# Will this change to a Trainium2 kernel pass its check?

The kernel runs 3 model parts in a row (loftr, wavlm, wan) on the 8 cores of one Trainium2 chip. It is written with Tile and Bass and kept as a source tree under src/, which a build step joins into one file. The check builds it, runs it in the instruction-level simulator with the race detector on, and compares the outputs with a reference. The source before the change passes.

## The change

~~~diff
--- a/src/common/matmul.py
+++ b/src/common/matmul.py
@@ -13,7 +13,7 @@
                 wait(t, k)
             ins = nc.tensor.matmul(
                 bank[:, t * n : (t + 1) * n],
-                lhsT=w[:, k, (first + t) * 128 : (first + t + 1) * 128],
+                lhsT=(w(k) if callable(w) else w[:, k, :])[:, (first + t) * 128 : (first + t + 1) * 128],
                 rhs=x(k) if callable(x) else x[:, k, :],
                 start=False,
                 stop=last and k == ks[-1],
--- a/src/common/norms.py
+++ b/src/common/norms.py
@@ -26,11 +26,21 @@
     h.act.then(h.nc.scalar.activation(out, x, ACT.Ln, bias=eps, scale=scale))
     return h.act.up(h.nc.scalar.activation(out, out, ACT.Exp, bias=factor, scale=-0.5))
 def gain_and_bias(h, *, x, out, gain, bias, kt, chunks=()):
-    h.dve.wait(h.dve, h.dve.n)
+    nc, act, dve = h.nc, h.act, h.dve
+    have = dve.n
+    act.wait(dve, have)
+    dve.wait(dve, have)
     for k in range(kt):
         dst = chunks[k // 3][:, k % 3, :] if chunks else out[:, k, :]
-        ins = h.nc.vector.tensor_scalar(dst, x[:, k, :], gain[:, k : k + 1], bias[:, k : k + 1], ALU.mult, ALU.add)
+        g, b = gain[:, k : k + 1], bias[:, k : k + 1]
+        if k % 3 == 2:
+            act.up(nc.scalar.activation(dst, x[:, k, :], ACT.Identity, bias=b, scale=g))
+        else:
+            ins = nc.vector.tensor_scalar(dst, x[:, k, :], g, b, ALU.mult, ALU.add)
+        if k % 3 == 1:
+            dve.up(ins)
         if chunks and k % 3 == 2:
-            h.dve.holds(chunks[k // 3], at=h.dve.up(ins))
-    return h.dve.n if chunks else h.dve.up(ins)
+            dve.holds(chunks[k // 3], at=dve.n)
+            act.holds(chunks[k // 3], at=act.n)
+    return [(dve, dve.n), (act, act.n)]
 
--- /dev/null
+++ b/src/common/warm.py
@@ -0,0 +1,6 @@
+def warm(h, k, bank, count):
+    rhs = k["ident"][:, :].unsqueeze(1).to_broadcast([128, 4, 128])
+    for _ in range(count):
+        ins = h.nc.tensor.matmul(bank[:, :], lhsT=k["ident"][:, :], rhs=rhs, start=True, stop=True)
+    return h.pe.up(ins)
+
--- a/src/loftr/attend.py
+++ b/src/loftr/attend.py
@@ -2,8 +2,9 @@
 from src.loftr.config import HEADS, KT, N, NA, PAIRS
 ALU, ACT = mybir.AluOpType, mybir.ActivationFunctionType
 BF16 = mybir.dt.bfloat16
-def inside(h, k, t):
+def inside(h, k, t, q):
     nc, pe, dve = h.nc, h.pe, h.dve
+    pe.wait(dve, q)
     mask = k["causal"][:, :].unsqueeze(1).to_broadcast([N, 6, N])
     for part in range(2):
         bank = h.bank[4 + part]
--- a/src/loftr/close.py
+++ b/src/loftr/close.py
@@ -21,7 +21,8 @@
     return norms.gain_and_bias(h, x=t["l_n"], out=t["l_h"], gain=k["vecs"][:, G_M : G_M + KT], bias=k["vecs"][:, B_M : B_M + KT], kt=KT)
 def feed_forward(h, k, t, have):
     nc, pe, act, dve = h.nc, h.pe, h.act, h.dve
-    pe.wait(dve, have)
+    for lane, count in have:
+        pe.wait(lane, count)
     hid = []
     for part in range(2):
         bank = h.bank[6 + part]
--- a/src/loftr/front.py
+++ b/src/loftr/front.py
@@ -61,33 +61,34 @@
         x = e[rows, :].rearrange("p (k n) -> p k n", **shape)
         ins = nc.vector.scalar_tensor_tensor(out, z, 1.0, x, ALU.add, ALU.max)
     return dve.up(ins)
-def project(h, s, k, t, have):
+def _weights(h, s, name):
+    def wait(tile, kk):
+        if tile == 0 and kk in (0, KT // 2):
+            h.pe.wait(*s.at["l", name, kk // (KT // 2)])
+    return wait
+def keys_values(h, s, k, t, have):
     nc, pe, act, dve = h.nc, h.pe, h.act, h.dve
     hT = t["l_h"]
-    pe.wait(dve, have)
+    for lane, count in have:
+        pe.wait(lane, count)
     pe.wait(s.small, s.small.n)
-    def weights(name):
-        def wait(tile, kk):
-            if tile == 0 and kk in (0, KT // 2):
-                pe.wait(*s.at["l", name, kk // (KT // 2)])
-        return wait
     matmul.bias_cols(nc, h.bank[3][:, 0:480], t["l_bias"][0:6, 1, :], k["pick80"], 6, N)
-    keys = pe.up(matmul.weight_cols(nc, h.bank[3], t["l_wk"], hT, range(KT), 6, N, wait=weights("k")))
-    ins = matmul.token_rows(nc, h.bank[4:6], hT, t["l_wv"], t["l_bv"], k["ones"], KT, N, 384, wait=weights("v"))
-    vals = pe.up(ins)
-    matmul.bias_cols(nc, h.bank[6][:, 0:480], t["l_bias"][0:6, 0, :], k["pick80"], 6, N)
-    qs = pe.up(matmul.weight_cols(nc, h.bank[6], t["l_wq"], hT, range(KT), 6, N, wait=weights("q")))
+    keys = pe.up(matmul.weight_cols(nc, h.bank[3], t["l_wk"], hT, range(KT), 6, N, wait=_weights(h, s, "k")))
+    vals = pe.up(matmul.token_rows(nc, h.bank[4:6], hT, t["l_wv"], t["l_bv"], k["ones"], KT, N, 384, wait=_weights(h, s, "v")))
     kT = feature_map(h, h.bank[3], keys, t["l_e1"], [(slice(0, 128), t["l_kT"][:, :, :])])
     act.wait(pe, vals)
     for part in range(2):
         src = h.bank[4 + part][0:N, 0:384].rearrange("p (a b) -> p a b", b=64)
         ins = nc.scalar.copy(t["l_v1"][:, part * 6 : part * 6 + 6, 0:64], src)
-    v1 = act.up(ins)
-    qbd = feature_map(
+    return kT, act.up(ins)
+def queries(h, k, t):
+    nc, pe = h.nc, h.pe
+    matmul.bias_cols(nc, h.bank[6][:, 0:480], t["l_bias"][0:6, 0, :], k["pick80"], 6, N)
+    qs = pe.up(matmul.weight_cols(nc, h.bank[6], t["l_wq"], t["l_h"], range(KT), 6, N))
+    return feature_map(
         h, h.bank[6], qs, t["l_e2"],
         [(slice(0, 64), t["l_qbd"][0:64, :, 0, :]), (slice(64, 128), t["l_qbd"][64:128, :, 1, :])],
     )
-    return kT, v1, qbd
 def states(h, k, t, kT, v1):
     nc, pe, act, dve = h.nc, h.pe, h.act, h.dve
     pe.wait(dve, kT)
--- a/src/loftr/layer.py
+++ b/src/loftr/layer.py
@@ -1,4 +1,5 @@
 from src.common import consts, vectors
+from src.common.warm import warm
 from src.common.lanes import GELU, LN_EXP
 from src.loftr import attend, close, front
 def _names(t, *names):
@@ -24,24 +25,28 @@
         h.pe.wait(h.pool, picks)
         h.act.wait(h.pool, zeroed)
         h.dve.wait(h.pool, zeroed)
-        kT, v1, qbd = front.project(h, s, k, t, have)
+        kT, v1 = front.keys_values(h, s, k, t, have)
         front.states(h, k, t, kT, v1)
-        h.pe.holds(*_names(t, "xrow", "kT", "knat", "v1", "h", "wk", "wv", "wq", "bias", "bv", "vrows"), *h.bank)
+        used = [*h.bank[0:6], h.bank[7]]
+        h.pe.holds(*_names(t, "xrow", "kT", "knat", "v1", "h", "wk", "wv", "bias", "bv", "vrows"), *used)
         h.pe.holds(*(k[n] for n in ("ident", "ones", "pick80")))
-        h.dve.holds(*_names(t, "xT", "c", "sq", "rs", "n", "h", "kT", "e1", "e2", "qbd", "v1", "send"), *h.bank)
+        h.dve.holds(*_names(t, "xT", "c", "sq", "rs", "n", "h", "kT", "e1", "v1", "send"), *used)
         h.dve.holds(*(k[n] for n in ("ident", "ones", "vecs")))
-        h.act.holds(*_names(t, "c", "sq", "e1", "e2", "v1", "knat", "send"), *h.bank)
-        h.pool.holds(*(k[n] for n in ("flip", "swap", "causal", "pick80", "pick64", "earlier", "every", "percore", "cols", "table", "eye")))
+        h.act.holds(*_names(t, "c", "sq", "e1", "v1", "knat", "send", "n", "h"), k["vecs"], *used)
+        h.pool.holds(t["l_qbd"], *(k[n] for n in ("flip", "swap", "causal", "pick80", "pick64", "earlier", "every", "percore", "cols", "table", "eye")))
 def inside(h, k, t):
     with h.section("loftr_inside"):
-        attend.inside(h, k, t)
-        vectors.turn(h, k["vecs"], t["l_vrows"], 12, 24, k["ident"], h.bank[6])
-        h.pe.holds(*_names(t, "kT", "qbd", "vrows"), k["ident"], *h.bank[4:7])
-        h.dve.holds(t["l_sm"], k["causal"], k["vecs"], *h.bank[4:7])
+        attend.inside(h, k, t, front.queries(h, k, t))
+        vectors.turn(h, k["vecs"], t["l_vrows"], 12, 24, k["ident"], h.bank[7])
+        warm(h, k, h.bank[3], 4)
+        h.pe.holds(*_names(t, "kT", "qbd", "vrows", "wq", "h", "bias"), k["ident"], k["pick80"], *h.bank[3:8])
+        h.act.holds(t["l_e2"])
+        h.dve.holds(*_names(t, "sm", "e2", "qbd"), k["causal"], k["vecs"], *h.bank[4:8])
 def prefix(h, k, t):
     with h.section("loftr_prefix"):
         attend.before(h, k, t)
-        h.pe.holds(t["l_got"], k["earlier"], k["every"], *h.bank[0:2])
+        warm(h, k, h.bank[7], 10)
+        h.pe.holds(t["l_got"], k["earlier"], k["every"], k["ident"], *h.bank[0:2], h.bank[7])
         h.act.holds(t["l_pre"], h.bank[0])
         h.dve.holds(t["l_pre"], h.bank[1])
 def closing(h, k, t):
@@ -54,7 +59,7 @@
         h.pe.holds(*_names(t, "sm", "v1", "qbd", "pab", "mix", "mixT", "x1b", "sq", "h", "hid", "wo", "wup", "wdown", "bias"), *h.bank)
         h.pe.holds(*(k[n] for n in ("ident", "ones", "pick80")))
         h.dve.holds(*_names(t, "rs", "mix", "x1", "xT", "c", "sq", "n", "h", "y"), k["vecs"], *h.bank)
-        h.act.holds(*_names(t, "mixT", "x1", "x1b", "c", "sq", "hid"), *h.bank)
+        h.act.holds(*_names(t, "mixT", "x1", "x1b", "c", "sq", "hid", "n", "h"), k["vecs"], *h.bank)
 def rows_out(h, k, t):
     with h.section("loftr_rows"):
         close.token_major(h, k, t)
--- a/src/schedule.py
+++ b/src/schedule.py
@@ -35,12 +35,14 @@
     wavlm.zeros(h, k, w)
     exchange.scatter(tc, (l["l_got"][:, :], l["l_send"][:, :]), pattern=exchange.ROWS)
     loftr.inside(h, k, l)
+    with h.section("small_wavlm", [s.late]):
+        wavlm_loads.small_loads(h, s.late, nc.scalar, k, w, ins)
     loftr.prefix(h, k, l)
     exchange.scatter(tc, (l["l_pab"][:, :], l["l_pre"][:, :]), pattern=exchange.ROWS)
-    with s.block(h, "stream_wavlm", gate=l["l_pab"], small=s.late):
+    with h.section("small_wan", [s.late]):
+        wan_loads.vector_rows(h, s.late, nc.scalar, k["rows2"], ins)
+    with s.block(h, "stream_wavlm", gate=l["l_pab"]):
         loftr_front.later_loads(s, l, ins, ("mdown",))
-        wavlm_loads.small_loads(h, s.late, nc.sync, k, w, ins)
-        wan_loads.vector_rows(h, s.late, nc.sync, k["rows2"], ins)
         wavlm_loads.loads(s, w, ins)
         wan_loads.slot_columns(h, s, n, ins)
     loftr.closing(h, k, l)
@@ -49,47 +51,52 @@
     wavlm.project(h, s, k, w, l["l_y"], l["l_y"][:, :, 0:NA])
     exchange.gather(tc, (flat(w["w_kg"]), flat3(w["w_ks"])), (w["w_vg"][:, :, :], w["w_vs"][:, :]))
     loftr.rows_out(h, k, l)
+    wan.keep_warm(h, k, 14)
+    wavlm.attention(h, s, k, w, l["l_y"], l["l_y"][:, :, 0:NA])
     with s.block(h, "stream_mod", gate=w["w_vg"], small=s.late):
+        wan_loads.mem_rows(s, n, ins)
         wavlm_loads.ffn_loads(s, w, ins)
         wan_loads.mod_columns(s, n, ins, 0)
         wan_loads.mod_columns(s, n, ins, 1)
         wan_loads.late_small(h, s.late, nc.sync, n, ins)
-    wavlm.attention(h, s, k, w, l["l_y"], l["l_y"][:, :, 0:NA])
     exchange.gather(tc, *((flat(w[f"w_xg{c}"]), flat3(w[f"w_nb{c}"])) for c in range(2)))
+    wan.mem_columns(h, k, n)
     wan.modulation(h, k, n)
     exchange.gather(tc, (n["n_modg"][:, :].rearrange("p (r c) -> p r c", r=8), n["n_msend"][:, :]))
     exchange.quiet_gather(tc, y0_all[:, :, :], l["l_ynat"][:, :], "R p f -> S R p f", w["w_xg1"][:, :, :, :])
     with s.block(h, "stream_cross", gate=w["w_xg1"]):
         wan_loads.cross_columns(s, n, ins)
+        wan_loads.square(s, n, ins, "cq", range(0, 1))
     wavlm.feed_forward(h, k, w)
     exchange.scatter(tc, *((flat(w[f"w_parts{c}"]), flat(w[f"w_part{c}"])) for c in range(2)))
     wan.spread(h, k, n)
-    wan.fold(h, n, range(0, 4))
-    wan.mem_columns(h, k, n)
+    wan.fold(h, n, range(0, 6))
+    wan.cross_project(h, k, n)
     with s.block(h, "stream_o", gate=w["w_parts1"]):
-        wan_loads.square(s, n, ins, "cq", range(0, 3))
+        wan_loads.square(s, n, ins, "cq", range(1, 3))
+        wan_loads.square(s, n, ins, "o", range(0, 1))
     wavlm.finish(h, k, w)
+    exchange.quiet_gather(
+        tc, n["n_kv2g"][:, :, :, :, :].rearrange("p t a r c -> p (t a) r c"), flat(n["n_kvs2"], "p t a c -> p (t a) c"),
+        "R p j c -> S p j R c", w["w_parts1"][:, :, :, :])
     wan.input_norm(h, k, n, w)
     exchange.gather(tc, (flat(n["n_ng"]), flat3(n["n_wn"])))
-    wan.fold(h, n, range(4, 6))
-    wan.cross_project(h, k, n)
-    with s.block(h, "stream_cq", gate=n["n_ng"], small=s.late):
-        wan_loads.rope_rows(h, s.late, nc.sync, n, ins)
+    wan.rope_tables(h, k, n)
+    with s.block(h, "stream_cq", gate=n["n_ng"]):
         wan_loads.square(s, n, ins, "cq", range(3, 4))
-        wan_loads.square(s, n, ins, "o", range(0, 2))
+        wan_loads.square(s, n, ins, "o", range(1, 3))
+    wan.keep_warm(h, k, 8)
     wan.queries_keys(h, k, n)
     exchange.gather(tc, (n["n_sg"][:, :], n["n_srow"][:, :]), pattern="R p f -> S (R p) f")
-    exchange.quiet_gather(
-        tc, n["n_kv2g"][:, :, :, :, :].rearrange("p t a r c -> p (t a) r c"), flat(n["n_kvs2"], "p t a c -> p (t a) c"),
-        "R p j c -> S p j R c", n["n_sg"][:, :])
-    wan.rope_tables(h, k, n)
     wan.values_rope(h, k, n)
+    wan.keep_warm(h, k, 6, bank=5)
     with s.block(h, "stream_co", gate=n["n_sg"]):
-        wan_loads.square(s, n, ins, "o", range(2, 4))
+        wan_loads.square(s, n, ins, "o", range(3, 4))
         wan_loads.square(s, n, ins, "co", range(0, 2))
     wan.self_attention(h, k, n)
     exchange.scatter(tc, (flat(n["n_recv"]), flat(n["n_send"])))
     wan.cross_keys(h, k, n)
+    wan.keep_warm(h, k, 8)
     wan.zeros(h, n)
     wavlm.rows_out(h, k, w)
     with s.block(h, "stream_last", gate=n["n_recv"]):
@@ -99,6 +106,7 @@
         wan_loads.feed_forward(s, n, ins)
     exchange.gather(tc, *((flat(n[f"n_hg{c}"]), flat3(n[f"n_h3{c}"])) for c in range(4)))
     exchange.quiet_gather(tc, y1_all[:, :, :], w["w_ynat"][:, :], "R p f -> S R p f", n["n_hg3"][:, :, :, :])
+    wan.keep_warm(h, k, 10)
     wan.feed_forward(h, k, n)
     exchange.scatter(tc, *((flat(n[f"n_parts{c}"]), flat(n[f"n_part{c}"])) for c in range(4)))
     y0 = outs[0]
--- a/src/wan/layer.py
+++ b/src/wan/layer.py
@@ -1,5 +1,6 @@
 from src.common import ffn
 from src.common.lanes import GELU, LN_EXP
+from src.common.warm import warm
 from src.wan import close, crosskv, mod, qkv, rope, selfatt, tokens
 from src.wan.config import B_UP, KA, KB, KT, QA, QB, UP_ROWS, UP_TILES
 def _names(t, *ns):
@@ -15,6 +16,10 @@
         mod.columns(h, k, t, h.bank[7])
         h.pe.holds(*_names(t, "wmod", "sc"), h.bank[7])
         h.dve.holds(t["n_msend"], k["vecs2"], h.bank[7])
+def keep_warm(h, k, count, bank=7):
+    with h.section("warm"):
+        warm(h, k, h.bank[bank], count)
+        h.pe.holds(k["ident"], h.bank[bank])
 def mem_columns(h, k, t):
     with h.section("wan_mem"):
         crosskv.turn_mem(h, k, t, h.bank[0:3])
@@ -41,6 +46,7 @@
 def fold(h, t, rows):
     with h.section("wan_fold"):
         mod.fold(h, t, rows)
+        h.act.holds(*_names(t, "raw", "mods", "junk32"))
         h.dve.holds(*_names(t, "raw", "mods", "wf", "junk32"))
 def rope_tables(h, k, t):
     with h.section("wan_tables"):
@@ -62,12 +68,16 @@
         h.dve.holds(*_names(t, "kq", "bslot"), k["vecs2"], *h.bank[0:6])
 def values_rope(h, k, t):
     with h.section("wan_rope"):
+        done = []
+        for i, slot in enumerate((KA, KB, QA, QB)):
+            done.append(rope.rotate(
+                h, k, t, at=qkv.AT[slot], n=qkv.WIDTH[slot], bank=h.bank[i], buffer=i % 2, free=done[i - 2] if i > 1 else 0,
+                table=512 if slot == QB else 0))
         qkv.values(h, t)
-        for i, slot in enumerate((KA, KB, QA, QB)):
-            rope.rotate(h, k, t, at=qkv.AT[slot], n=qkv.WIDTH[slot], bank=h.bank[i], have=0, table=512 if slot == QB else 0)
         h.pe.holds(*_names(t, "ng", "wf", "kq"), k["swap"], *h.bank[0:4], *h.bank[6:8])
         h.act.holds(t["n_v"], *h.bank[6:8])
-        h.dve.holds(*_names(t, "v", "kq", "cs", "t1", "t2", "rot"), *h.bank[0:4], *h.bank[6:8])
+        h.pool.holds(*_names(t, "kq", "cs", "t1"))
+        h.dve.holds(*_names(t, "v", "cs", "t1", "t2", "rot"), *h.bank[0:4], *h.bank[6:8])
 def self_attention(h, k, t):
     with h.section("wan_selfatt"):
         keys, rq = selfatt.scales(h, k, t)
@@ -87,9 +97,9 @@
         x3b = tokens.cross_output(h, k, t, cmix)
         tokens.second_norm(h, k, t, x3b)
         h.table(GELU)
-        h.pe.holds(*_names(t, "mixB", "bias", "x2b", "sq", "q2p", "k2T", "p2", "pT2", "kv2g", "cmix", "wco", "x3b"))
+        h.pe.holds(*_names(t, "mixB", "bias", "x2b", "sq", "q2p", "k2T", "p2", "pT2", "kv2g", "cmix", "wco0", "wco1", "wco2", "wco3", "x3b"))
         h.pe.holds(k["pick64"], k["ones"], k["ident"], *h.bank)
-        h.act.holds(*_names(t, "x2", "x2b", "sq", "rs", "p2", "neg", "tot", "pT2", "cmix", "x3", "x3b", "c"), *h.bank)
+        h.act.holds(*_names(t, "x2", "x2b", "sq", "rs", "p2", "neg", "tot", "pT2", "cmix", "x3", "x3b", "c", "n", "mods"), *h.bank)
         h.dve.holds(*_names(t, "mixB", "x2", "mods", "q2p", "rs", "neg", "tot", "p2", "pT2", "cmix", "x3", "c", "n"), w["w_y"], *h.bank)
 def feed_forward(h, k, t):
     with h.section("wan_ffn"):
--- a/src/wan/loads.py
+++ b/src/wan/loads.py
@@ -4,6 +4,7 @@
 def slots(me):
     return (me // 2) * 3 + (me % 2) * 2, (me // 2) * 3 + 1
 def vector_rows(h, lane, engine, rows, ins):
+    lane.holds(rows)
     def up(dst, src):
         lane.up(engine.dma_start(out=dst, in_=src), 16)
     def lines(name):
@@ -20,8 +21,9 @@
     up(rows[G_CQ : G_CQ + 12, :], lines("g_cqn"))
     up(rows[G_CK : G_CK + 12, :], lines("g_ckn"))
     up(rows[B_UP : B_UP + 5, 0:112], ins["wan_b_up"].rearrange("(n p) -> n p", p=112))
+def mem_rows(s, t, ins):
+    s.halves(("n", "mem"), t["n_mem"], ins["wan_mem"], parts=1)
 def cross_columns(s, t, ins):
-    s.halves(("n", "mem"), t["n_mem"], ins["wan_mem"], parts=1)
     for i, name in enumerate(("w_ck", "w_cv")):
         s.load(t["n_wckv"][:, :, i * 192 : i * 192 + 192], weight_view(ins["wan_" + name]), t["n_wckv"])
 def mod_columns(s, t, ins, part):
@@ -35,9 +37,8 @@
         s.load(t["n_raw"][:, :, i, :], weight_view(ins["wan_" + name])[:, :, bass.ds(first * 128, 256)], t["n_raw"])
 def square(s, t, ins, name, parts):
     src = weight_view(ins["wan_w_" + name])
-    for i in parts:
-        rows = slice(3 * i, 3 * i + 3)
-        s.load(t["n_w" + name][:, rows, :], src[:, rows, :], t["n_w" + name])
+    for q in parts:
+        s.load(t[f"n_w{name}{q}"][:, :, :], src[:, 3 * q : 3 * q + 3, :], t[f"n_w{name}{q}"])
 def feed_forward(s, t, ins):
     s.load(t["n_wup"][:, :, :], weight_view(ins["wan_w_up"]), t["n_wup"])
     s.load(t["n_wdown"][:, :, :], ins["wan_w_down"].rearrange("(k p) n -> p k n", p=112), t["n_wdown"])
@@ -46,12 +47,10 @@
         lane.up(engine.dma_start(out=t["n_bias"][:, i, :], in_=ins["wan_" + name].rearrange("(n p) -> n p", p=128)), 16)
     for i, name in enumerate(("b_ck", "b_cv")):
         lane.up(engine.dma_start(out=t["n_bckv"][0:1, i * 192 : i * 192 + 192], in_=ins["wan_" + name].unsqueeze(0)), 16)
-    lane.holds(t["n_bias"], t["n_bckv"])
-def rope_rows(h, lane, engine, t, ins):
     half = h.me(engine) % 2
     for i, name in enumerate(("cos", "sin")):
         src = ins["wan_" + name].rearrange("(a p) d -> p a d", p=128)
         lane.up(engine.dma_start(out=t["n_csn"][:, i * 6 : i * 6 + 4, :], in_=src), 16)
         lane.up(engine.dma_start(out=t["n_csn"][:, i * 6 + 4 : i * 6 + 6, :], in_=src[:, bass.ds(half * 2, 2), :]), 16)
-    lane.holds(t["n_csn"])
+    lane.holds(t["n_bias"], t["n_bckv"], t["n_csn"])
 
--- a/src/wan/mod.py
+++ b/src/wan/mod.py
@@ -49,15 +49,20 @@
     dve.then(ins)
     return dve.up(nc.vector.tensor_tensor(t["n_bslot"][:, 0:6], t["n_bslot"][:, 0:6], k["vecs2"][:, B_SLOT : B_SLOT + 6], ALU.add))
 def fold(h, t, rows):
-    nc, dve = h.nc, h.dve
-    half = h.me(nc.vector) % 2
+    nc, act, dve = h.nc, h.act, h.dve
     wf = t["n_wf"][:, :, :, :].rearrange("p k (a e) c -> p k a e c", e=2)
+    halves = [h.me(e) % 2 for e in (nc.scalar, nc.vector)]
+    done = []
     for kk in rows:
         for slot in range(2):
-            at = half * 128 if slot == 0 else (1 - half) * 128
-            top, low = (t["n_raw"][:, i, :, bass.ds(at, 128)] for i in (kk, 6 + kk))
+            at = [x * 128 if slot == 0 else (1 - x) * 128 for x in halves]
+            low = t["n_raw"][:, 6 + kk, :, bass.ds(at[0], 128)]
+            top = t["n_raw"][:, kk, :, bass.ds(at[1], 128)]
             tmp = t["n_junk32"][:, slot, :, :]
-            dve.then(nc.vector.tensor_scalar(tmp, low, t["n_mods"][:, SCALE1 + 6 + kk : SCALE1 + 7 + kk], None, ALU.mult))
-            dve.then(nc.vector.scalar_tensor_tensor(
-                wf[:, kk, :, slot, :], top, t["n_mods"][:, SCALE1 + kk : SCALE1 + kk + 1], tmp, ALU.mult, ALU.add))
+            if len(done) > 1:
+                act.wait(dve, done[-2])
+            have = act.up(nc.scalar.activation(tmp, low, ACT.Copy, scale=t["n_mods"][:, SCALE1 + 6 + kk : SCALE1 + 7 + kk]))
+            dve.wait(act, have)
+            done.append(dve.up(nc.vector.scalar_tensor_tensor(
+                wf[:, kk, :, slot, :], top, t["n_mods"][:, SCALE1 + kk : SCALE1 + kk + 1], tmp, ALU.mult, ALU.add)))
 
--- a/src/wan/plan.py
+++ b/src/wan/plan.py
@@ -1,9 +1,9 @@
 from src.common.arena import BF16, F32
 ROWS = [
     ("n_wmod", [128, 12, 1152], BF16, "W1", 36864),
-    ("n_wo", [128, 12, 1536], BF16, "W1", 0),
-    ("n_wcq", [128, 12, 1536], BF16, "W1", 36864),
-    ("n_wco", [128, 12, 1536], BF16, "W2", 0),
+    *((f"n_wo{q}", [128, 3, 1536], BF16, "W1", 9216 * q) for q in range(4)),
+    *((f"n_wcq{q}", [128, 3, 1536], BF16, "W1", 36864 + 9216 * q) for q in range(4)),
+    *((f"n_wco{q}", [128, 3, 1536], BF16, "W2", 9216 * q) for q in range(4)),
     ("n_wup", [128, 12, 560], BF16, "W1", 0),
     ("n_wdown", [112, 5, 1536], BF16, "W1", 13440),
     *((f"n_hg{c}", [128, 8, 3, 64], BF16, "W1", 36864 + 3072 * c) for c in range(4)),
@@ -32,14 +32,14 @@
     ("n_bckv", [1, 384], BF16, "CK", 8544),
     ("n_wn", [128, 6, 64], BF16, "AC", 29888),
     ("n_ng", [128, 8, 6, 64], BF16, "W2", 18432),
-    ("n_csn", [128, 12, 64], BF16, "AC", 35264),
+    ("n_csn", [128, 12, 64], BF16, "W1", 64512),
     ("n_dup", [128, 12, 128], BF16, "W2", 24576),
     ("n_cs", [128, 2, 768], BF16, "WM", 24576),
     ("n_kq", [128, 1792], BF16, "WM", 0),
     ("n_rot", [128, 1792], BF16, "WM", 3584),
     ("n_sqr", [128, 2, 512], BF16, "WM", 7168),
-    ("n_t1", [128, 512], BF16, "WM", 9216),
-    ("n_t2", [128, 512], BF16, "WM", 10240),
+    ("n_t1", [128, 2, 512], BF16, "WM", 9216),
+    ("n_t2", [128, 2, 512], BF16, "AC", 33472),
     ("n_rk", [128, 512], F32, "WM", 11264),
     ("n_p", [128, 3, 512], BF16, "WM", 13312),
     ("n_v", [128, 4, 256], BF16, "WM", 16384),
--- a/src/wan/rope.py
+++ b/src/wan/rope.py
@@ -14,15 +14,17 @@
         lane, copy = (act, nc.scalar.copy) if b else (dve, nc.vector.tensor_copy)
         lane.wait(pe, turned)
         lane.up(copy(t["n_cs"][:, b, :], view))
-def rotate(h, k, t, *, at, n, bank, have, table=0):
-    nc, pe, dve = h.nc, h.pe, h.dve
+def rotate(h, k, t, *, at, n, bank, buffer, free, table=0):
+    nc, pe, dve, pool = h.nc, h.pe, h.dve, h.pool
     x = t["n_kq"][:, at : at + n]
-    pe.wait(dve, have)
     done = pe.up(nc.tensor.matmul(bank[:, 0:n], lhsT=k["swap"][:, :], rhs=x, start=True, stop=True))
     cos, sin = (t["n_cs"][:, i, table : table + n] for i in (0, 1))
-    dve.wait(dve, dve.n)
-    nc.vector.tensor_tensor(t["n_t1"][:, 0:n], x, cos, ALU.mult)
+    t1, t2 = (t[name][:, buffer, 0:n] for name in ("n_t1", "n_t2"))
+    pool.wait(dve, free)
+    first = pool.up(nc.gpsimd.tensor_tensor(t1, x, cos, ALU.mult))
     dve.wait(pe, done)
-    dve.then(nc.vector.tensor_tensor(t["n_t2"][:, 0:n], bank[:, 0:n], sin, ALU.mult))
-    return dve.up(nc.vector.tensor_tensor(t["n_rot"][:, at : at + n], t["n_t1"][:, 0:n], t["n_t2"][:, 0:n], ALU.add))
+    dve.wait(dve, free)
+    dve.then(nc.vector.tensor_tensor(t2, bank[:, 0:n], sin, ALU.mult))
+    dve.wait(pool, first)
+    return dve.up(nc.vector.tensor_tensor(t["n_rot"][:, at : at + n], t1, t2, ALU.add))
 
--- a/src/wan/tokens.py
+++ b/src/wan/tokens.py
@@ -5,6 +5,8 @@
 ALU, ACT = mybir.AluOpType, mybir.ActivationFunctionType
 def tiles(bank, n=N):
     return bank[:, 0 : 6 * n].rearrange("p (k n) -> p k n", n=n)
+def quarters(t, name):
+    return lambda k: t[f"n_w{name}{k // 3}"][:, k % 3, :]
 def gated(h, t, *, banks, done, gate, base, out):
     nc, dve = h.nc, h.dve
     counts = []
@@ -26,9 +28,9 @@
         j, i = divmod(head, 3)
         return t["n_mixB"][:, j, :] if i == 1 else recv[:, 2 * j + i // 2, 0, :]
     done = matmul.square(
-        h, banks=h.bank[2:4], w=t["n_wo"], x=mix, bias=t["n_bias"][:, 0, :], pick=k["pick64"],
+        h, banks=h.bank[2:4], w=quarters(t, "o"), x=mix, bias=t["n_bias"][:, 0, :], pick=k["pick64"],
         ready=[lambda: pe.wait(dve, mixB), lambda: None])
-    pe.holds(t["n_wo"], t["n_recv"], at=done[1])
+    pe.holds(*(t[f"n_wo{q}"] for q in range(4)), t["n_recv"], at=done[1])
     x2 = gated(h, t, banks=h.bank[2:4], done=done, gate=GATE1, base=lambda b: y, out="n_x2")
     counts = []
     for b in range(2):
@@ -39,9 +41,9 @@
     nc, pe, act, dve = h.nc, h.pe, h.act, h.dve
     banks = h.bank[5:7]
     done = matmul.square(
-        h, banks=banks, w=t["n_wcq"], x=t["n_x2b"], bias=t["n_bias"][:, 1, :], pick=k["pick64"],
+        h, banks=banks, w=quarters(t, "cq"), x=t["n_x2b"], bias=t["n_bias"][:, 1, :], pick=k["pick64"],
         ready=halves(lambda c: pe.wait(act, c), x2b))
-    pe.holds(t["n_wcq"], at=done[1])
+    pe.holds(*(t[f"n_wcq{q}"] for q in range(4)), at=done[1])
     total = h.bank[7][:, 0:N]
     for b, bank in enumerate(banks):
         act.wait(pe, done[b])
@@ -91,7 +93,7 @@
 def cross_output(h, k, t, cmix):
     nc, pe, act, dve = h.nc, h.pe, h.act, h.dve
     done = matmul.square(
-        h, banks=h.bank[2:4], w=t["n_wco"], x=t["n_cmix"], bias=t["n_bias"][:, 2, :], pick=k["pick64"],
+        h, banks=h.bank[2:4], w=quarters(t, "co"), x=t["n_cmix"], bias=t["n_bias"][:, 2, :], pick=k["pick64"],
         ready=halves(lambda c: pe.wait(*c), cmix))
     x3b = []
     for b in range(2):
--- a/src/wavlm/attend.py
+++ b/src/wavlm/attend.py
@@ -5,10 +5,10 @@
 def window_attention(h, s, k, t):
     nc, pe, act, dve = h.nc, h.pe, h.act, h.dve
     first = (h.me(nc.tensor) // 4) * 4
-    window = h.me(nc.scalar) // 4
+    window = h.me(nc.sync) // 4
     vg = t["w_vg"][:, :, :].rearrange("p (w a b) f -> p w a b f", w=2, a=2)
     for b in range(2):
-        s.v.up(nc.scalar.dma_start(out=t["w_vn"][b * 64 : b * 64 + 64, :, :], in_=vg[:, window, :, b, :]), 16)
+        s.v.up(nc.sync.dma_start(out=t["w_vn"][b * 64 : b * 64 + 64, :, :], in_=vg[:, window, :, b, :]), 16)
     s.v.holds(t["w_vn"], t["w_vg"])
     def score(pair, out):
         nc.tensor.matmul(out, lhsT=k["flip"][:, :], rhs=t["w_pos"][:, pair, :], start=True, stop=False, skip_group_check=True)
--- a/src/wavlm/close.py
+++ b/src/wavlm/close.py
@@ -22,7 +22,8 @@
     act.wait(dve, x1)
     x1b = act.up(nc.scalar.copy(t["w_x1b"][:, :, :], t["w_x1"][:, :, :]))
     have = _norm(h, k, t, "w_x1", "w_x1b", x1b, G_A, B_A, "w_n")
-    act.wait(dve, have)
+    act.wait(*have[0])
+    act.wait(*have[1])
     for c in range(2):
         act.holds(t[f"w_nb{c}"], at=act.up(nc.scalar.copy(t[f"w_nb{c}"][:, :, :], t["w_n"][:, 3 * c : 3 * c + 3, :])))
 def finish(h, k, t):
--- a/src/wavlm/layer.py
+++ b/src/wavlm/layer.py
@@ -29,7 +29,7 @@
         h.table(GELU)
         h.pe.holds(*_names(t, "kg", "qbd", "pos", "p", "vn", "pT", "mixT", "wo", "bias", "x1b", "sq"), *used)
         h.pe.holds(*(k[n] for n in ("ident", "flip", "pick64", "ones")))
-        h.act.holds(*_names(t, "p", "pT", "neg", "sum", "mixT", "x1", "x1b", "c", "sq", "rs", "n"), *used)
+        h.act.holds(*_names(t, "p", "pT", "neg", "sum", "mixT", "x1", "x1b", "c", "sq", "rs", "n"), k["vecs2"], *used)
         h.dve.holds(*_names(t, "p", "pT", "neg", "sum", "vn", "mixT", "x1", "c", "rs", "n"), src, k["vecs2"], *used)
 def feed_forward(h, k, t):
     with h.section("wavlm_ffn"):
@@ -47,7 +47,7 @@
         close.finish(h, k, t)
         h.pe.holds(*_names(t, "parts0", "parts1", "bias", "x2b", "sq"), k["pick64"], k["ident"], k["ones"], *used)
         h.dve.holds(*_names(t, "x2", "n", "c", "rs", "y"), k["vecs2"], *used)
-        h.act.holds(*_names(t, "x2", "x2b", "c", "sq", "rs"), *used)
+        h.act.holds(*_names(t, "x2", "x2b", "c", "sq", "rs", "y"), k["vecs2"], *used)
 def rows_out(h, k, t):
     with h.section("wavlm_rows"):
         close.token_major(h, k, t)
~~~

## Review

The change moves tiles in src/wan/plan.py, splits weights into quarters and shares work with the scalar and gpsimd engines. How do lanes count, wait, hold a tile and open a section in src/common/lanes.py?

~~~text
$ cat -n src/common/lanes.py | sed -n '1,49p'
1	from contextlib import contextmanager
2	LN_EXP, GELU = "natural_log_exp_and_others", "gelu_apprx_tanh_and_others"
3	class Lane:
4	    def __init__(self, tc, engine, name):
5	        self.e, self.sem, self.n, self.held = engine, tc.alloc_semaphore(name), 0, []
6	    def up(self, ins, by=1):
7	        ins.then_inc(self.sem, by)
8	        self.n += by
9	        return self.n
10	    def then(self, ins):
11	        self.wait(self, self.up(ins))
12	        return self.n
13	    def wait(self, lane, count):
14	        if count:
15	            self.e.wait_ge(lane.sem, count)
16	    def holds(self, *tensors, at=None):
17	        self.held.append((at, [t[:] for t in tensors]))
18	class Hands:
19	    def __init__(self, tc):
20	        self.tc, self.nc = tc, tc.nc
21	        nc = tc.nc
22	        self.pe, self.act, self.dve, self.pool = (
23	            Lane(tc, e, n) for e, n in ((nc.tensor, "pe"), (nc.scalar, "act"), (nc.vector, "dve"), (nc.gpsimd, "pool"))
24	        )
25	        self.sp = Lane(tc, nc.sync, "sp")
26	        self.lanes = [self.pe, self.act, self.dve, self.pool, self.sp]
27	        self._me = {}
28	        self.bank = [nc.alloc_psum_tensor(f"bank{i}", [128, 512]) for i in range(8)]
29	    def me(self, engine):
30	        key = str(engine.engine)
31	        if key not in self._me:
32	            self._me[key] = engine.partition_id()
33	        return self._me[key]
34	    def table(self, name):
35	        self.nc.scalar.preload_act_table_set(name)
36	    @contextmanager
37	    def section(self, name, extra=()):
38	        done = {}
39	        lanes = [*self.lanes, *extra]
40	        for lane in lanes:
41	            lane.n, lane.held = 0, []
42	        with self.tc.tile_critical(name=name, done=done):
43	            yield
44	            for lane in lanes:
45	                assert lane.n or not lane.held, f"{name}: {lane.sem} holds tensors but never counts"
46	                if lane.n:
47	                    done[(lane.sem, lane.n)] = []
48	                for at, tensors in lane.held:
49	                    done.setdefault((lane.sem, at or lane.n), []).extend(tensors)
~~~

src/common/lanes.py lines 37-49 reset counts per section and hand tensors held at a lane count to tile_critical at line 42. The same lines left open how bytes are given to tiles. How does src/schedule.py order the sections, streams and collectives, and where are the tiles and small lanes made?

~~~text
$ cat -n src/schedule.py | sed -n '1,80p'
1	from src.common import consts, exchange
2	from src.common.arena import Arena, BF16
3	from src.common.lanes import Hands, Lane
4	from src.common.stream import Stream
5	from src.loftr import front as loftr_front
6	from src.loftr import layer as loftr
7	from src.loftr import plan as loftr_plan
8	from src.loftr.config import NA, NB
9	from src.wan import layer as wan
10	from src.wan import loads as wan_loads
11	from src.wan import plan as wan_plan
12	from src.wavlm import layer as wavlm
13	from src.wavlm import plan as wavlm_plan
14	from src.wavlm import qkv as wavlm_loads
15	def flat(t, pattern="p a b c -> p a (b c)"):
16	    return t[:, :, :, :].rearrange(pattern)
17	def flat3(t):
18	    return t[:, :, :].rearrange("p a b -> p (a b)")
19	def run(tc, ins, outs):
20	    nc = tc.nc
21	    arena = Arena(nc)
22	    h = Hands(tc)
23	    s = Stream(tc)
24	    s.small, s.rows, s.late, s.v = (Lane(tc, None, n) for n in ("small", "rows", "late", "v"))
25	    k = arena.plan(consts.ROWS)
26	    l, w, n = arena.plan(loftr_plan.ROWS), arena.plan(wavlm_plan.ROWS), arena.plan(wan_plan.ROWS)
27	    ins = {name: v[:] for name, v in ins.items()}
28	    ins["table"] = nc.inline_tensor(consts.table_data(), name="table_in")[:, :]
29	    ins["percore"] = nc.inline_tensor(consts.per_core_data().reshape(8 * 128, consts.PER_CORE), name="percore_in")[:, :]
30	    y0_all = nc.dram_tensor("y0_all", [8, 80, 768], BF16)
31	    y1_all = nc.dram_tensor("y1_all", [8, 64, 768], BF16)
32	    loftr.opening(h, s, k, l, ins)
33	    with s.block(h, "stream_loftr"):
34	        loftr_front.later_loads(s, l, ins, ("o", "mup"))
35	    wavlm.zeros(h, k, w)
36	    exchange.scatter(tc, (l["l_got"][:, :], l["l_send"][:, :]), pattern=exchange.ROWS)
37	    loftr.inside(h, k, l)
38	    loftr.prefix(h, k, l)
39	    exchange.scatter(tc, (l["l_pab"][:, :], l["l_pre"][:, :]), pattern=exchange.ROWS)
40	    with s.block(h, "stream_wavlm", gate=l["l_pab"], small=s.late):
41	        loftr_front.later_loads(s, l, ins, ("mdown",))
42	        wavlm_loads.small_loads(h, s.late, nc.sync, k, w, ins)
43	        wan_loads.vector_rows(h, s.late, nc.sync, k["rows2"], ins)
44	        wavlm_loads.loads(s, w, ins)
45	        wan_loads.slot_columns(h, s, n, ins)
46	    loftr.closing(h, k, l)
47	    wavlm.vector_table(h, k, w)
48	    wan.cond(h, k, n)
49	    wavlm.project(h, s, k, w, l["l_y"], l["l_y"][:, :, 0:NA])
50	    exchange.gather(tc, (flat(w["w_kg"]), flat3(w["w_ks"])), (w["w_vg"][:, :, :], w["w_vs"][:, :]))
51	    loftr.rows_out(h, k, l)
52	    with s.block(h, "stream_mod", gate=w["w_vg"], small=s.late):
53	        wavlm_loads.ffn_loads(s, w, ins)
54	        wan_loads.mod_columns(s, n, ins, 0)
55	        wan_loads.mod_columns(s, n, ins, 1)
56	        wan_loads.late_small(h, s.late, nc.sync, n, ins)
57	    wavlm.attention(h, s, k, w, l["l_y"], l["l_y"][:, :, 0:NA])
58	    exchange.gather(tc, *((flat(w[f"w_xg{c}"]), flat3(w[f"w_nb{c}"])) for c in range(2)))
59	    wan.modulation(h, k, n)
60	    exchange.gather(tc, (n["n_modg"][:, :].rearrange("p (r c) -> p r c", r=8), n["n_msend"][:, :]))
61	    exchange.quiet_gather(tc, y0_all[:, :, :], l["l_ynat"][:, :], "R p f -> S R p f", w["w_xg1"][:, :, :, :])
62	    with s.block(h, "stream_cross", gate=w["w_xg1"]):
63	        wan_loads.cross_columns(s, n, ins)
64	    wavlm.feed_forward(h, k, w)
65	    exchange.scatter(tc, *((flat(w[f"w_parts{c}"]), flat(w[f"w_part{c}"])) for c in range(2)))
66	    wan.spread(h, k, n)
67	    wan.fold(h, n, range(0, 4))
68	    wan.mem_columns(h, k, n)
69	    with s.block(h, "stream_o", gate=w["w_parts1"]):
70	        wan_loads.square(s, n, ins, "cq", range(0, 3))
71	    wavlm.finish(h, k, w)
72	    wan.input_norm(h, k, n, w)
73	    exchange.gather(tc, (flat(n["n_ng"]), flat3(n["n_wn"])))
74	    wan.fold(h, n, range(4, 6))
75	    wan.cross_project(h, k, n)
76	    with s.block(h, "stream_cq", gate=n["n_ng"], small=s.late):
77	        wan_loads.rope_rows(h, s.late, nc.sync, n, ins)
78	        wan_loads.square(s, n, ins, "cq", range(3, 4))
79	        wan_loads.square(s, n, ins, "o", range(0, 2))
80	    wan.queries_keys(h, k, n)
~~~

src/schedule.py up to line 80 puts the small loads on s.late inside stream blocks that carry s.late. Which wan tiles share the bytes of n_csn at W1 64512, n_t2 at AC 33472, n_mem, n_kv2g and the quarter tiles?

~~~text
$ cat -n src/wan/plan.py | sed -n '1,72p'
1	from src.common.arena import BF16, F32
2	ROWS = [
3	    ("n_wmod", [128, 12, 1152], BF16, "W1", 36864),
4	    ("n_wo", [128, 12, 1536], BF16, "W1", 0),
5	    ("n_wcq", [128, 12, 1536], BF16, "W1", 36864),
6	    ("n_wco", [128, 12, 1536], BF16, "W2", 0),
7	    ("n_wup", [128, 12, 560], BF16, "W1", 0),
8	    ("n_wdown", [112, 5, 1536], BF16, "W1", 13440),
9	    *((f"n_hg{c}", [128, 8, 3, 64], BF16, "W1", 36864 + 3072 * c) for c in range(4)),
10	    *((f"n_part{c}", [128, 8, 3, 64], BF16, "W1", 49152 + 3072 * c) for c in range(4)),
11	    *((f"n_parts{c}", [128, 8, 3, 64], BF16, "W1", 61440 + 3072 * c) for c in range(4)),
12	    ("n_raw", [128, 12, 3, 256], BF16, "WM", 0),
13	    ("n_wckv", [128, 12, 384], BF16, "WM", 18432),
14	    ("n_wf", [128, 6, 6, 128], BF16, "WF", 0),
15	    ("n_mem", [128, 2, 1536], BF16, "W1", 18432),
16	    ("n_memT", [128, 12, 256], BF16, "W1", 24576),
17	    ("n_junk", [128, 1536], BF16, "W2", 27648),
18	    ("n_junk32", [128, 2, 3, 128], F32, "W2", 30720),
19	    ("n_kvs2", [128, 2, 2, 192], BF16, "AC", 23744),
20	    ("n_kv2g", [128, 2, 2, 8, 192], BF16, "AC", 0),
21	    ("n_k2T", [128, 12, 256], BF16, "AC", 12288),
22	    ("n_modg", [128, 72], F32, "CK", 15456),
23	    ("n_mods", [128, 72], F32, "CK", 15744),
24	    ("n_sc", [128, 12], BF16, "CK", 16032),
25	    ("n_mod0", [128, 12], BF16, "CK", 16064),
26	    ("n_bslot", [128, 8], F32, "CK", 16096),
27	    ("n_btmp", [128, 6], F32, "CK", 16320),
28	    ("n_msend", [128, 9], F32, "CK", 16160),
29	    ("n_gg", [128, 12], F32, "CK", 16224),
30	    ("n_r2", [128, 2], F32, "CK", 16288),
31	    ("n_bias", [12, 4, 128], BF16, "CK", 7264),
32	    ("n_bckv", [1, 384], BF16, "CK", 8544),
33	    ("n_wn", [128, 6, 64], BF16, "AC", 29888),
34	    ("n_ng", [128, 8, 6, 64], BF16, "W2", 18432),
35	    ("n_csn", [128, 12, 64], BF16, "AC", 35264),
36	    ("n_dup", [128, 12, 128], BF16, "W2", 24576),
37	    ("n_cs", [128, 2, 768], BF16, "WM", 24576),
38	    ("n_kq", [128, 1792], BF16, "WM", 0),
39	    ("n_rot", [128, 1792], BF16, "WM", 3584),
40	    ("n_sqr", [128, 2, 512], BF16, "WM", 7168),
41	    ("n_t1", [128, 512], BF16, "WM", 9216),
42	    ("n_t2", [128, 512], BF16, "WM", 10240),
43	    ("n_rk", [128, 512], F32, "WM", 11264),
44	    ("n_p", [128, 3, 512], BF16, "WM", 13312),
45	    ("n_v", [128, 4, 256], BF16, "WM", 16384),
46	    ("n_pT", [128, 4, 768], BF16, "WM", 18432),
47	    ("n_srow", [1, 1024], BF16, "AC", 25280),
48	    ("n_sg", [8, 1024], BF16, "AC", 31424),
49	    ("n_neg", [128, 6], F32, "AC", 23296),
50	    ("n_tot", [128, 6], F32, "AC", 23328),
51	    ("n_rq", [128, 6], F32, "AC", 23360),
52	    ("n_send", [128, 8, 2, 64], BF16, "AC", 18432),
53	    ("n_recv", [128, 8, 2, 64], BF16, "AC", 20480),
54	    ("n_mixB", [128, 4, 64], BF16, "AC", 22784),
55	    ("n_x2", [128, 12, 64], F32, "W2", 36864),
56	    ("n_x2b", [128, 12, 64], BF16, "W2", 39936),
57	    ("n_x3", [128, 12, 64], F32, "W2", 41472),
58	    ("n_x3b", [128, 12, 64], BF16, "W2", 44544),
59	    ("n_q2p", [128, 6, 4, 64], BF16, "WM", 0),
60	    ("n_p2", [128, 6, 256], BF16, "WM", 3072),
61	    ("n_pT2", [128, 12, 128], BF16, "WM", 6144),
62	    ("n_cmix", [128, 12, 64], BF16, "WM", 9216),
63	    ("n_c", [128, 12, 64], F32, "WM", 10752),
64	    ("n_sq", [128, 12, 64], BF16, "WM", 13824),
65	    ("n_n", [128, 12, 64], BF16, "WM", 15360),
66	    *((f"n_h3{c}", [128, 3, 64], BF16, "WM", 16896 + 384 * c) for c in range(4)),
67	    ("n_rs", [128, 64], F32, "AC", 22528),
68	    ("n_hid", [112, 5, 512], BF16, "WM", 18432),
69	    ("n_y", [128, 12, 64], BF16, "WM", 0),
70	    ("n_ynat", [128, 768], BF16, "WM", 3072),
71	    ("n_yall", [128, 8, 768], BF16, "AC", 0),
72	]
~~~

Which wavlm tiles lie in W1, W2, WM, AC and CK, and at which offsets, beside the wan tiles loaded or written earlier by the change?

~~~text
$ cat -n src/wavlm/plan.py | sed -n '1,38p'
1	from src.common.arena import BF16, F32
2	ROWS = [
3	    ("w_wk", [128, 6, 768], BF16, "W2", 0),
4	    ("w_wv", [128, 6, 768], BF16, "W2", 9216),
5	    ("w_wq", [128, 6, 768], BF16, "W2", 18432),
6	    ("w_wo", [128, 6, 768], BF16, "W2", 27648),
7	    ("w_wup", [128, 6, 384], BF16, "W2", 36864),
8	    ("w_wdown", [128, 3, 768], BF16, "W2", 41472),
9	    ("w_bias", [6, 5, 128], BF16, "CK", 10336),
10	    ("w_bv", [1, 768], BF16, "CK", 11616),
11	    ("w_mixT", [128, 6, 64], BF16, "CK", 13152),
12	    ("w_vs", [64, 768], BF16, "CK", 13920),
13	    ("w_pos", [128, 6, 256], BF16, "WF", 0),
14	    ("w_qbd", [128, 6, 2, 64], BF16, "WF", 3072),
15	    ("w_vn", [128, 2, 768], BF16, "WF", 4608),
16	    ("w_vg", [64, 8, 768], BF16, "AC", 0),
17	    ("w_kg", [128, 8, 6, 64], BF16, "AC", 12288),
18	    ("w_ks", [128, 6, 64], BF16, "AC", 18432),
19	    ("w_neg", [128, 6], F32, "AC", 19200),
20	    ("w_sum", [128, 6], F32, "AC", 19232),
21	    ("w_x1", [128, 6, 64], F32, "AC", 19456),
22	    ("w_x1b", [128, 6, 64], BF16, "AC", 20992),
23	    ("w_rs", [128, 64], F32, "AC", 21760),
24	    ("w_sq", [128, 6, 64], BF16, "AC", 22016),
25	    ("w_p", [128, 6, 256], BF16, "AC", 25280),
26	    ("w_pT", [128, 12, 128], BF16, "AC", 28352),
27	    ("w_c", [128, 6, 64], F32, "AC", 31424),
28	    ("w_n", [128, 6, 64], F32, "AC", 32960),
29	    *((f"w_nb{c}", [128, 3, 64], BF16, "AC", 34496 + 384 * c) for c in range(2)),
30	    ("w_hid", [128, 3, 512], BF16, "AC", 35264),
31	    *((f"w_xg{c}", [128, 8, 3, 64], BF16, "W2", 3072 * c) for c in range(2)),
32	    *((f"w_part{c}", [128, 8, 3, 64], BF16, "W2", 6144 + 3072 * c) for c in range(2)),
33	    *((f"w_parts{c}", [128, 8, 3, 64], BF16, "W2", 12288 + 3072 * c) for c in range(2)),
34	    ("w_x2", [128, 6, 64], F32, "AC", 25280),
35	    ("w_x2b", [128, 6, 64], BF16, "AC", 26816),
36	    ("w_y", [128, 6, 64], BF16, "AC", 27584),
37	    ("w_ynat", [64, 768], BF16, "AC", 28352),
38	]
~~~

The arena also carries the loftr tiles. Which loftr tiles share the regions, and at which offsets?

~~~text
$ cat -n src/loftr/plan.py | sed -n '1,37p'
1	from src.common.arena import BF16, F32
2	ROWS = [
3	    ("l_wk", [128, 6, 768], BF16, "W1", 0),
4	    ("l_wv", [128, 6, 768], BF16, "W1", 9216),
5	    ("l_wq", [128, 6, 768], BF16, "W1", 18432),
6	    ("l_wo", [128, 6, 768], BF16, "W1", 27648),
7	    ("l_wup", [128, 6, 1536], BF16, "W1", 36864),
8	    ("l_wdown", [128, 12, 768], BF16, "W1", 55296),
9	    ("l_bias", [12, 5, 128], BF16, "CK", 7264),
10	    ("l_bv", [1, 768], BF16, "CK", 8544),
11	    ("l_vrows", [128, 128], BF16, "CK", 10080),
12	    ("l_xrow", [80, 768], BF16, "AC", 1856),
13	    ("l_xT", [128, 6, 80], BF16, "AC", 3392),
14	    ("l_c", [128, 6, 80], F32, "AC", 4352),
15	    ("l_sq", [128, 6, 80], BF16, "AC", 6272),
16	    ("l_rs", [128, 80], F32, "AC", 7232),
17	    ("l_n", [128, 6, 80], BF16, "AC", 7552),
18	    ("l_h", [128, 6, 80], BF16, "AC", 8512),
19	    ("l_kT", [128, 6, 80], BF16, "AC", 9472),
20	    ("l_e1", [128, 480], F32, "AC", 10432),
21	    ("l_e2", [128, 480], F32, "AC", 12352),
22	    ("l_qbd", [128, 6, 2, 80], BF16, "AC", 14272),
23	    ("l_v1", [80, 12, 65], BF16, "AC", 16192),
24	    ("l_knat", [80, 768], BF16, "AC", 17760),
25	    ("l_send", [128, 780], BF16, "AC", 19296),
26	    ("l_got", [128, 780], BF16, "AC", 26496),
27	    ("l_pre", [128, 780], BF16, "AC", 28064),
28	    ("l_pab", [128, 780], BF16, "AC", 29632),
29	    ("l_sm", [80, 12, 80], BF16, "AC", 33344),
30	    ("l_x1", [128, 6, 80], F32, "AC", 36864),
31	    ("l_mix", [80, 768], BF16, "AC", 10432),
32	    ("l_mixT", [128, 6, 80], BF16, "AC", 12352),
33	    ("l_x1b", [128, 6, 80], BF16, "AC", 17760),
34	    ("l_hid", [128, 12, 80], BF16, "AC", 20864),
35	    ("l_y", [128, 6, 80], BF16, "AC", 22784),
36	    ("l_ynat", [80, 768], BF16, "AC", 23744),
37	]
~~~

The plans show byte offsets under own names: n_csn now ends at W1 66048 inside l_wdown and n_wcq3, n_t2 starts at AC 33472 where n_sg ends. In src/wan/layer.py, which banks and tiles does each wan section hold, on which lanes?

~~~text
$ cat -n src/wan/layer.py | sed -n '1,80p'
1	from src.common import ffn
2	from src.common.lanes import GELU, LN_EXP
3	from src.wan import close, crosskv, mod, qkv, rope, selfatt, tokens
4	from src.wan.config import B_UP, KA, KB, KT, QA, QB, UP_ROWS, UP_TILES
5	def _names(t, *ns):
6	    return [t["n_" + n] for n in ns]
7	def cond(h, k, t):
8	    with h.section("wan_cond"):
9	        mod.silu(h, k, t)
10	        h.table(LN_EXP)
11	        h.act.holds(t["n_mods"], k["vecs2"])
12	        h.dve.holds(*_names(t, "sc", "mods"), k["vecs2"])
13	def modulation(h, k, t):
14	    with h.section("wan_mod"):
15	        mod.columns(h, k, t, h.bank[7])
16	        h.pe.holds(*_names(t, "wmod", "sc"), h.bank[7])
17	        h.dve.holds(t["n_msend"], k["vecs2"], h.bank[7])
18	def mem_columns(h, k, t):
19	    with h.section("wan_mem"):
20	        crosskv.turn_mem(h, k, t, h.bank[0:3])
21	        h.pe.holds(*_names(t, "mem", "memT"), k["ident"], *h.bank[0:3])
22	        h.act.holds(t["n_memT"], h.bank[1])
23	        h.dve.holds(t["n_memT"], h.bank[0], h.bank[2])
24	def cross_project(h, k, t):
25	    with h.section("wan_cross_project"):
26	        crosskv.project(h, k, t, h.bank[3:5])
27	        h.pe.holds(*_names(t, "memT", "wckv", "bckv"), k["ones"], *h.bank[3:5])
28	        h.act.holds(t["n_kvs2"], h.bank[4])
29	        h.dve.holds(t["n_kvs2"], h.bank[3])
30	def cross_keys(h, k, t):
31	    with h.section("wan_keys"):
32	        crosskv.keys(h, k, t, h.bank[0:3])
33	        h.pe.holds(t["n_kv2g"], k["ident"], *h.bank[0:3])
34	        h.act.holds(*_names(t, "kv2g", "junk", "r2", "gg", "k2T"), *h.bank[0:3])
35	        h.dve.holds(*_names(t, "kv2g", "gg", "r2", "k2T"), k["vecs2"], *h.bank[0:3])
36	def spread(h, k, t):
37	    with h.section("wan_spread"):
38	        mod.slot_bias(h, k, t, h.bank[5], mod.spread(h, t))
39	        h.pe.holds(*_names(t, "raw", "mod0"), h.bank[5])
40	        h.dve.holds(*_names(t, "mod0", "modg", "mods", "bslot", "btmp"), k["vecs2"], k["percore"], h.bank[5])
41	def fold(h, t, rows):
42	    with h.section("wan_fold"):
43	        mod.fold(h, t, rows)
44	        h.dve.holds(*_names(t, "raw", "mods", "wf", "junk32"))
45	def rope_tables(h, k, t):
46	    with h.section("wan_tables"):
47	        rope.tables(h, k, t, h.bank[4:6])
48	        h.pe.holds(t["n_dup"], k["ident"], *h.bank[4:6])
49	        h.act.holds(t["n_cs"], h.bank[5])
50	        h.dve.holds(*_names(t, "csn", "dup", "cs"), h.bank[4])
51	def input_norm(h, k, t, w):
52	    with h.section("wan_input"):
53	        close.input_norm(h, k, t, w, lambda i: None)
54	        h.pe.holds(w["w_y"], w["w_sq"], k["ones"], *h.bank[6:8])
55	        h.act.holds(w["w_c"], w["w_sq"], w["w_rs"], h.bank[7])
56	        h.dve.holds(w["w_y"], w["w_c"], w["w_rs"], t["n_wn"], *h.bank[6:8])
57	def queries_keys(h, k, t):
58	    with h.section("wan_qk"):
59	        qkv.project(h, k, t)
60	        h.pe.holds(*_names(t, "ng", "wf", "sqr"), k["cols"], *h.bank[0:6])
61	        h.act.holds(*_names(t, "sqr", "bslot"), *h.bank[0:6])
62	        h.dve.holds(*_names(t, "kq", "bslot"), k["vecs2"], *h.bank[0:6])
63	def values_rope(h, k, t):
64	    with h.section("wan_rope"):
65	        qkv.values(h, t)
66	        for i, slot in enumerate((KA, KB, QA, QB)):
67	            rope.rotate(h, k, t, at=qkv.AT[slot], n=qkv.WIDTH[slot], bank=h.bank[i], have=0, table=512 if slot == QB else 0)
68	        h.pe.holds(*_names(t, "ng", "wf", "kq"), k["swap"], *h.bank[0:4], *h.bank[6:8])
69	        h.act.holds(t["n_v"], *h.bank[6:8])
70	        h.dve.holds(*_names(t, "v", "kq", "cs", "t1", "t2", "rot"), *h.bank[0:4], *h.bank[6:8])
71	def self_attention(h, k, t):
72	    with h.section("wan_selfatt"):
73	        keys, rq = selfatt.scales(h, k, t)
74	        selfatt.attention(h, k, t, keys, rq)
75	        h.pe.holds(*_names(t, "sg", "rot", "p", "v", "pT"), k["ones"], k["ident"], *h.bank)
76	        h.act.holds(*_names(t, "rk", "rq", "p", "neg", "tot", "pT", "send", "bslot"), *h.bank)
77	        h.dve.holds(*_names(t, "rk", "rq", "rot", "p", "neg", "tot", "pT", "send", "bslot"), k["percore"], *h.bank)
78	def zeros(h, t):
79	    with h.section("wan_zeros"):
80	        h.pool.up(h.nc.gpsimd.memset(t["n_q2p"][:, :, 1:3, :], 0.0))
~~~

src/wan/layer.py lines 30-77 show wan_rope holding banks 6 and 7 beside n_ng and n_wf. Does qkv.values in src/wan/qkv.py fill banks 6 and 7 itself, or read what wan_qk left there, which keep_warm's bank 7 could overwrite?

~~~text
$ cat -n src/wan/qkv.py | sed -n '1,66p'
1	from concourse import bass, mybir
2	from src.wan.config import G_SLOT, KA, KB, QA, QB, VA
3	ALU, ACT = mybir.AluOpType, mybir.ActivationFunctionType
4	AT = {KA: 0, KB: 512, QA: 1024, QB: 1536}
5	WIDTH = {KA: 512, KB: 512, QA: 512, QB: 256}
6	def project(h, k, t):
7	    nc, pe, act, dve = h.nc, h.pe, h.act, h.dve
8	    ng, wf = t["n_ng"], t["n_wf"]
9	    half = h.me(nc.tensor) % 2
10	    cols = k["cols"]
11	    squares, have, sums = {}, {}, []
12	    rows = {KA: h.bank[4], KB: h.bank[4], QA: h.bank[5], QB: h.bank[5]}
13	    def add_squares(slot):
14	        sq = t["n_sqr"][:, order.index(slot) % 2, 0 : WIDTH[slot]]
15	        pe.wait(act, squares[slot])
16	        out = rows[slot]
17	        if slot == QB:
18	            for i in range(2):
19	                ins = nc.tensor.matmul(
20	                    out[0:1, i * 256 : i * 256 + 256], lhsT=cols[:, 2 + i : 3 + i], rhs=sq, start=False, stop=True, skip_group_check=True)
21	        else:
22	            which = 1 if slot == KB else 0
23	            ins = nc.tensor.matmul(
24	                out[0:1, :], lhsT=cols[:, which : which + 1], rhs=sq, start=slot != KB, stop=slot == KB, skip_group_check=True)
25	        sums.append(pe.up(ins))
26	    order = [KA, KB, QA, QB]
27	    for i, slot in enumerate(order):
28	        n = WIDTH[slot]
29	        out = h.bank[i][:, 0:n]
30	        for kk in range(6):
31	            rhs = ng[:, bass.ds(half * 4, 4), kk, :] if slot == QB else ng[:, :, kk, :]
32	            ins = nc.tensor.matmul(out, lhsT=wf[:, kk, slot, :], rhs=rhs, start=kk == 0, stop=kk == 5)
33	        done = pe.up(ins)
34	        if i:
35	            add_squares(order[i - 1])
36	        act.wait(pe, done)
37	        if i >= 2:
38	            act.wait(pe, sums[i - 2])
39	        squares[slot] = act.up(nc.scalar.activation(t["n_sqr"][:, i % 2, 0:n], out, ACT.Square, bias=t["n_bslot"][:, slot : slot + 1]))
40	        dve.wait(act, squares[slot])
41	        have[slot] = dve.up(nc.vector.tensor_scalar(
42	            t["n_kq"][:, AT[slot] : AT[slot] + n], out, t["n_bslot"][:, slot : slot + 1],
43	            k["vecs2"][:, G_SLOT + slot : G_SLOT + slot + 1], ALU.add, ALU.mult))
44	    add_squares(QB)
45	    act.wait(pe, sums[1])
46	    act.up(nc.scalar.copy(t["n_srow"][0:1, 0:512], h.bank[4][0:1, :]))
47	    act.holds(t["n_srow"], at=act.n)
48	    dve.wait(pe, sums[3])
49	    dve.up(nc.vector.tensor_copy(t["n_srow"][0:1, 512:1024], h.bank[5][0:1, :]))
50	    dve.holds(t["n_srow"], at=dve.n)
51	    return have
52	def values(h, t):
53	    nc, pe, act, dve = h.nc, h.pe, h.act, h.dve
54	    for b in range(2):
55	        bank = h.bank[6 + b]
56	        for r in range(4 * b, 4 * b + 4):
57	            out = bank[(r % 2) * 64 : (r % 2) * 64 + 64, ((r // 2) % 2) * 256 : ((r // 2) % 2) * 256 + 256]
58	            for kk in range(6):
59	                ins = nc.tensor.matmul(
60	                    out, lhsT=t["n_ng"][:, r, kk, :], rhs=t["n_wf"][:, kk, VA : VA + 2, :], start=kk == 0, stop=kk == 5,
61	                    skip_group_check=True,
62	                )
63	        done = pe.up(ins)
64	        lane, copy = (act, nc.scalar.copy) if b else (dve, nc.vector.tensor_copy)
65	        lane.wait(pe, done)
66	        lane.up(copy(t["n_v"][:, 2 * b : 2 * b + 2, :], bank[:, :].rearrange("p (a c) -> p a c", a=2)))
~~~

In src/wan/qkv.py lines 52-66 values fills banks 6 and 7 itself, so nothing is carried from wan_qk there. Which src lines call activation with which function, and which wait on s.v?

~~~text
$ grep -rnE 'activation\(|ACT\.|s\.at\[|s\.v\b|s\.late|s\.small|\.warm|bank\[6\]|bank\[7\]' src
src/wan/tokens.py:45:    total = h.bank[7][:, 0:N]
src/wan/tokens.py:48:        sq = act.up(nc.scalar.activation(t["n_sq"][:, 6 * b : 6 * b + 6, :], tiles(bank), ACT.Square))
src/wan/tokens.py:107:        banks=(h.bank[6], h.bank[7]), c=t["n_c"][:, :, :], sq=t["n_sq"][:, :, :], rs=t["n_rs"][:, :],
src/wan/layer.py:15:        mod.columns(h, k, t, h.bank[7])
src/wan/layer.py:16:        h.pe.holds(*_names(t, "wmod", "sc"), h.bank[7])
src/wan/layer.py:17:        h.dve.holds(t["n_msend"], k["vecs2"], h.bank[7])
src/wan/layer.py:55:        h.act.holds(w["w_c"], w["w_sq"], w["w_rs"], h.bank[7])
src/wan/close.py:9:        banks=(h.bank[6], h.bank[7]), c=w["w_c"][:, :, :], sq=w["w_sq"][:, :, :], rs=w["w_rs"][:, :],
src/wan/crosskv.py:39:        act.then(nc.scalar.activation(t["n_junk"][:, :], src, ACT.Square, accum_out=t["n_r2"][:, tt : tt + 1]))
src/wan/crosskv.py:63:                ins = nc.scalar.activation(out, src, ACT.Copy, scale=g)
src/wan/mod.py:8:    half = act.up(nc.scalar.activation(t["n_mods"][:, 0:12], cond, ACT.Tanh, scale=0.5))
src/wan/qkv.py:39:        squares[slot] = act.up(nc.scalar.activation(t["n_sqr"][:, i % 2, 0:n], out, ACT.Square, bias=t["n_bslot"][:, slot : slot + 1]))
src/wan/selfatt.py:11:    done = pe.up(nc.tensor.matmul(h.bank[6][:, :], lhsT=k["ones"][0:8, :], rhs=sg[0:8, 0:512], start=True, stop=True))
src/wan/selfatt.py:14:        ins = nc.tensor.matmul(h.bank[7][:, u : u + 1], lhsT=lhsT, rhs=k["ones"][0:8, 0:1], start=True, stop=True)
src/wan/selfatt.py:17:    rk = norms.rsqrt(h, t["n_rk"][:, :], h.bank[6][:, :], 1.0 / D, EPS)
src/wan/selfatt.py:19:    rq = norms.rsqrt(h, t["n_rq"][:, :], h.bank[7][:, 0:6], 1.0 / D, EPS, factor=math.log(SCALE))
src/wan/selfatt.py:76:    act.up(nc.scalar.activation(
src/wan/selfatt.py:77:        send[:, :, 0, :], h.bank[0][:, :].rearrange("p (s t) -> p s t", s=8), ACT.Identity, bias=t["n_bslot"][:, VA : VA + 1]))
src/wavlm/layer.py:16:        vectors.turn(h, k["vecs2"], k["rows2"], 0, ROWS_USED, k["ident"], h.bank[7])
src/wavlm/layer.py:17:        h.pe.holds(k["rows2"], k["ident"], h.bank[7])
src/wavlm/layer.py:18:        h.dve.holds(k["vecs2"], h.bank[7])
src/wavlm/layer.py:25:    with h.section("wavlm_attend", [s.v]):
src/wavlm/close.py:9:        banks=(h.bank[6], h.bank[7]), c=t["w_c"][:, :, :], sq=t["w_sq"][:, :, :], rs=t["w_rs"][:, :],
src/wavlm/attend.py:11:        s.v.up(nc.scalar.dma_start(out=t["w_vn"][b * 64 : b * 64 + 64, :, :], in_=vg[:, window, :, b, :]), 16)
src/wavlm/attend.py:12:    s.v.holds(t["w_vn"], t["w_vg"])
src/wavlm/attend.py:22:    pe.wait(s.v, s.v.n)
src/wavlm/qkv.py:44:    act.up(nc.scalar.activation(t["w_qbd"][0:64, :, 0, :], view[0:64], ACT.Copy, scale=0.125))
src/schedule.py:24:    s.small, s.rows, s.late, s.v = (Lane(tc, None, n) for n in ("small", "rows", "late", "v"))
src/schedule.py:40:    with s.block(h, "stream_wavlm", gate=l["l_pab"], small=s.late):
src/schedule.py:42:        wavlm_loads.small_loads(h, s.late, nc.sync, k, w, ins)
src/schedule.py:43:        wan_loads.vector_rows(h, s.late, nc.sync, k["rows2"], ins)
src/schedule.py:52:    with s.block(h, "stream_mod", gate=w["w_vg"], small=s.late):
src/schedule.py:56:        wan_loads.late_small(h, s.late, nc.sync, n, ins)
src/schedule.py:76:    with s.block(h, "stream_cq", gate=n["n_ng"], small=s.late):
src/schedule.py:77:        wan_loads.rope_rows(h, s.late, nc.sync, n, ins)
src/common/ffn.py:17:                counts.append(act.up(nc.scalar.activation(
src/common/ffn.py:18:                    hid[0:rows, i, :], banks[i][0:rows, :], ACT.Gelu_apprx_tanh, bias=bias[0:rows, i : i + 1])))
src/common/softmax.py:7:    return h.act.up(h.nc.scalar.activation(p, scores, ACT.Exp, bias=neg, scale=scale, accum_out=total))
src/common/norms.py:17:    squared = act.up(nc.scalar.activation(sq, c, ACT.Square))
src/common/norms.py:26:    h.act.then(h.nc.scalar.activation(out, x, ACT.Ln, bias=eps, scale=scale))
(63 lines in all)
~~~

The grep showed src/wan/crosskv.py line 63 using Copy with scale=g and src/wan/selfatt.py lines 76-77 using Identity with a bias column, and s.v waited in src/wavlm/attend.py line 22. In src/common/norms.py, which lane produces x before gain_and_bias?

~~~text
$ cat -n src/common/norms.py | sed -n '1,35p'
1	from concourse import mybir
2	ALU = mybir.AluOpType
3	ACT = mybir.ActivationFunctionType
4	def over_tiles(ap, kt):
5	    return ap.unsqueeze(1).to_broadcast([ap.shape[0], kt, ap.shape[-1]])
6	def center_and_scale(h, *, x, xb, ready, ones, banks, c, sq, rs, out, kt, n, eps):
7	    nc, pe, act, dve = h.nc, h.pe, h.act, h.dve
8	    d = float(kt * 128)
9	    b0, b1 = (b[:, 0:n] for b in banks)
10	    for k in range(kt):
11	        ready(k)
12	        ins = nc.tensor.matmul(b0, lhsT=ones, rhs=xb[:, k, :], start=k == 0, stop=k == kt - 1)
13	    summed = pe.up(ins)
14	    dve.wait(pe, summed)
15	    centred = dve.up(nc.vector.scalar_tensor_tensor(c, over_tiles(b0, kt), -1.0 / d, x, ALU.mult, ALU.add))
16	    act.wait(dve, centred)
17	    squared = act.up(nc.scalar.activation(sq, c, ACT.Square))
18	    pe.wait(act, squared)
19	    for k in range(kt):
20	        ins = nc.tensor.matmul(b1, lhsT=ones, rhs=sq[:, k, :], start=k == 0, stop=k == kt - 1)
21	    act.wait(pe, pe.up(ins))
22	    scale = rsqrt(h, rs, b1, 1.0 / d, eps)
23	    dve.wait(act, scale)
24	    return dve.up(nc.vector.tensor_tensor(out, c, over_tiles(rs, kt), ALU.mult))
25	def rsqrt(h, out, x, scale, eps, factor=0.0):
26	    h.act.then(h.nc.scalar.activation(out, x, ACT.Ln, bias=eps, scale=scale))
27	    return h.act.up(h.nc.scalar.activation(out, out, ACT.Exp, bias=factor, scale=-0.5))
28	def gain_and_bias(h, *, x, out, gain, bias, kt, chunks=()):
29	    h.dve.wait(h.dve, h.dve.n)
30	    for k in range(kt):
31	        dst = chunks[k // 3][:, k % 3, :] if chunks else out[:, k, :]
32	        ins = h.nc.vector.tensor_scalar(dst, x[:, k, :], gain[:, k : k + 1], bias[:, k : k + 1], ALU.mult, ALU.add)
33	        if chunks and k % 3 == 2:
34	            h.dve.holds(chunks[k // 3], at=h.dve.up(ins))
35	    return h.dve.n if chunks else h.dve.up(ins)
~~~

src/common/norms.py lines 6-35 have x produced by dve at line 24, so the new wait of act on dve.n orders x before the ACT Identity; callers' use of the returned list decides the rest. In src/wavlm/close.py, what do finish and _norm do with it, and into which tile?

~~~text
$ cat -n src/wavlm/close.py | sed -n '1,44p'
1	from concourse import mybir
2	from src.common import ffn, matmul, norms
3	from src.wavlm.config import B_A, B_M, EPS, G_A, G_M, KT, N
4	ALU = mybir.AluOpType
5	BF16 = mybir.dt.bfloat16
6	def _norm(h, k, t, x, xb, count, gain, bias, out):
7	    norms.center_and_scale(
8	        h, x=t[x][:, :, :], xb=t[xb], ready=lambda i: i or h.pe.wait(h.act, count), ones=k["ones"][:, :],
9	        banks=(h.bank[6], h.bank[7]), c=t["w_c"][:, :, :], sq=t["w_sq"][:, :, :], rs=t["w_rs"][:, :],
10	        out=t["w_c"][:, :, :], kt=KT, n=N, eps=EPS,
11	    )
12	    return norms.gain_and_bias(h, x=t["w_c"], out=t[out], gain=k["vecs2"][:, gain : gain + KT], bias=k["vecs2"][:, bias : bias + KT], kt=KT)
13	def project(h, k, t, x):
14	    nc, pe, act, dve = h.nc, h.pe, h.act, h.dve
15	    bank = h.bank[2]
16	    matmul.bias_cols(nc, bank[:, 0:384], t["w_bias"][:, 3, :], k["pick64"], 6, N)
17	    pe.wait(act, act.n)
18	    pe.wait(dve, dve.n)
19	    done = pe.up(matmul.weight_cols(nc, bank, t["w_wo"], t["w_mixT"], range(KT), 6, N))
20	    dve.wait(pe, done)
21	    x1 = dve.up(nc.vector.tensor_tensor(t["w_x1"][:, :, :], bank[:, 0:384].rearrange("p (k n) -> p k n", n=N), x, ALU.add))
22	    act.wait(dve, x1)
23	    x1b = act.up(nc.scalar.copy(t["w_x1b"][:, :, :], t["w_x1"][:, :, :]))
24	    have = _norm(h, k, t, "w_x1", "w_x1b", x1b, G_A, B_A, "w_n")
25	    act.wait(dve, have)
26	    for c in range(2):
27	        act.holds(t[f"w_nb{c}"], at=act.up(nc.scalar.copy(t[f"w_nb{c}"][:, :, :], t["w_n"][:, 3 * c : 3 * c + 3, :])))
28	def finish(h, k, t):
29	    nc, pe, act, dve = h.nc, h.pe, h.act, h.dve
30	    bank = h.bank[2]
31	    (done,) = ffn.fold(h, k, parts=[t["w_parts0"], t["w_parts1"]], bias=t["w_bias"][:, 4, :], banks=[bank])
32	    dve.wait(pe, done)
33	    x2 = dve.up(nc.vector.tensor_tensor(
34	        t["w_x2"][:, :, :], bank[:, 0:384].rearrange("p (k n) -> p k n", n=N), t["w_n"][:, :, :], ALU.add))
35	    act.wait(dve, x2)
36	    x2b = act.up(nc.scalar.copy(t["w_x2b"][:, :, :], t["w_x2"][:, :, :]))
37	    _norm(h, k, t, "w_x2", "w_x2b", x2b, G_M, B_M, "w_y")
38	def token_major(h, k, t):
39	    nc, pe, act = h.nc, h.pe, h.act
40	    view = h.bank[3][0:N, 0:384].bitcast(BF16)
41	    for i in range(KT):
42	        ins = nc.tensor.transpose(view[:, i * 128 : (i + 1) * 128], t["w_y"][:, i, :], k["ident"][:, :])
43	    act.wait(pe, pe.up(ins))
44	    act.up(nc.scalar.copy(t["w_ynat"][:, :], view))
~~~

src/wavlm/close.py lines 24-37 wait on the list or drop it. Bank 6 left the opening's holds. Do the lines of src/loftr/front.py from 80 on, states included, still touch bank 6, or read l_n, l_h, l_e2 or l_qbd there?

~~~text
$ cat -n src/loftr/front.py | sed -n '80,120p'
80	    kT = feature_map(h, h.bank[3], keys, t["l_e1"], [(slice(0, 128), t["l_kT"][:, :, :])])
81	    act.wait(pe, vals)
82	    for part in range(2):
83	        src = h.bank[4 + part][0:N, 0:384].rearrange("p (a b) -> p a b", b=64)
84	        ins = nc.scalar.copy(t["l_v1"][:, part * 6 : part * 6 + 6, 0:64], src)
85	    v1 = act.up(ins)
86	    qbd = feature_map(
87	        h, h.bank[6], qs, t["l_e2"],
88	        [(slice(0, 64), t["l_qbd"][0:64, :, 0, :]), (slice(64, 128), t["l_qbd"][64:128, :, 1, :])],
89	    )
90	    return kT, v1, qbd
91	def states(h, k, t, kT, v1):
92	    nc, pe, act, dve = h.nc, h.pe, h.act, h.dve
93	    pe.wait(dve, kT)
94	    view = h.bank[7][0:N, 0:384].bitcast(BF16)
95	    for i in range(KT):
96	        ins = nc.tensor.transpose(view[:, i * 128 : (i + 1) * 128], t["l_kT"][:, i, :], k["ident"][:, :])
97	    turned = pe.up(ins)
98	    act.wait(pe, turned)
99	    knat = act.up(nc.scalar.copy(t["l_knat"][:, :], view))
100	    pe.wait(act, max(knat, v1))
101	    done = []
102	    for block, (r0, r1) in enumerate(((0, NA), (NA, N))):
103	        for part in range(2):
104	            bank = h.bank[block * 2 + part]
105	            for i in range(3):
106	                p = part * 3 + i
107	                ins = nc.tensor.matmul(
108	                    bank[:, i * 130 : (i + 1) * 130], lhsT=t["l_knat"][r0:r1, p * 128 : (p + 1) * 128],
109	                    rhs=t["l_v1"][r0:r1, 2 * p : 2 * p + 2, :], start=True, stop=True,
110	                )
111	            done.append(pe.up(ins))
112	    out = t["l_send"][:, :].rearrange("p (b k e) -> p b k e", b=2, e=65)
113	    for i, count in enumerate(done):
114	        lane, copy = (act, nc.scalar.copy) if i % 2 else (dve, nc.vector.tensor_copy)
115	        lane.wait(pe, count)
116	        for half in range(2):
117	            rows = slice(half * 64, half * 64 + 64)
118	            src = h.bank[i][rows, 0:390].rearrange("p (k e) -> p k e", e=130)[:, :, half * 65 : half * 65 + 65]
119	            ins = copy(out[rows, i // 2, (i % 2) * 3 : (i % 2) * 3 + 3, :], src)
120	        lane.up(ins)
~~~

The lines 80-120 of src/loftr/front.py showed bank 6 read for the queries alone at lines 86-89, with states on banks 0-3 and 7. cross_project now writes n_kvs2 at AC 23744, the bytes of l_ynat, which a quiet gather sends; the reuse of a send's source stays open. Does the check agree that the changed kernel passes?

## Verdict

1. The change splits norms between dve and ACT, moves loads, queries and cross_project, and moves n_csn and n_t2.
2. Norm: norms.py line 24 makes x on dve; act now waits dve.n. Callers that use the returned list wait on both lanes (wavlm/close.py 25, loftr/close.py 24), while finish (wavlm/close.py) drops it, and the changed sections hold outputs and gains on act.
3. Memory: n_csn is W1 64512 plus 1536 = 66048, after n_wmod's end 36864 plus 27648 = 64512; n_wcq3 loads after rope_tables, which holds csn. n_t2 starts at AC 33472, the end of n_sg (31424 plus 2048); w_n below it is last read by finish (wavlm/close.py 34), traced earlier.
4. Rope: pool and dve wait for the add two turns before, so each half of t1 and t2 is free. Fold: done[-2] is the prior use of the same slot.
5. Banks: qkv.values fills 6 and 7 itself (qkv.py 54-63), so keep_warm destroys nothing there. The queries' bank 6 leaves the opening and is held in inside.
6. Copy with scale=g and Identity with a bias column already run (crosskv.py 63, selfatt.py 77).
7. Open: kvs2 overwrites AC 23744, l_ynat's bytes, sooner after its quiet gather; Tile's tracking of send sources was not read. It weighs most and likely holds.

Forecast: passes.

## The check

~~~text
tile_stack_loftr_wavlm_wan.py: 37 modules, 1867 lines
Relative error of output 0 in the simulator: 3.018e-03
Relative error of output 1 in the simulator: 8.437e-03
Relative error of output 2 in the simulator: 8.072e-03
1 passed
~~~

## What the pass rests on

The check passed with errors of 3.018e-03, 8.437e-03 and 8.072e-03. late_small now loads n_csn in stream_mod, ahead of the wavlm feed_forward whose w_hid lies at AC 35264, the old place of n_csn. In what order does the changed schedule trace late_small, feed_forward and rope_tables?

~~~text
$ grep -rnE 'late_small|wavlm\.feed_forward|rope_tables|n_csn|w_hid' src
src/wan/layer.py:51:def rope_tables(h, k, t):
src/wan/rope.py:7:    dup = dve.up(nc.vector.tensor_copy(out, t["n_csn"][:, :, :].unsqueeze(3).to_broadcast([128, 12, 64, 2])))
src/wan/plan.py:35:    ("n_csn", [128, 12, 64], BF16, "W1", 64512),
src/wan/loads.py:45:def late_small(h, lane, engine, t, ins):
src/wan/loads.py:53:        lane.up(engine.dma_start(out=t["n_csn"][:, i * 6 : i * 6 + 4, :], in_=src), 16)
src/wan/loads.py:54:        lane.up(engine.dma_start(out=t["n_csn"][:, i * 6 + 4 : i * 6 + 6, :], in_=src[:, bass.ds(half * 2, 2), :]), 16)
src/wan/loads.py:55:    lane.holds(t["n_bias"], t["n_bckv"], t["n_csn"])
src/wavlm/layer.py:38:        have = ffn.up(h, x=x, w=t["w_wup"], bias=bias, hid=t["w_hid"], tiles=FF_TILES, rows=128, banks=h.bank)
src/wavlm/layer.py:40:        ffn.down(h, hid=t["w_hid"], w=t["w_wdown"], part=_names(t, "part0", "part1"), tiles=FF_TILES, rows=128, banks=h.bank, have=have, reuse=FF_TILES)
src/wavlm/layer.py:42:        h.act.holds(t["w_hid"], k["vecs2"], *h.bank)
src/wavlm/plan.py:30:    ("w_hid", [128, 3, 512], BF16, "AC", 35264),
src/schedule.py:61:        wan_loads.late_small(h, s.late, nc.sync, n, ins)
src/schedule.py:70:    wavlm.feed_forward(h, k, w)
src/schedule.py:84:    wan.rope_tables(h, k, n)
~~~

The schedule traces late_small at line 61, feed_forward at line 70 and rope_tables at line 84, and w_hid lies at AC 35264. With n_csn put back at AC 35264, does the check report a bad read of n_csn, and does it name w_hid as the other tensor?

The placement of n_csn at W1 64512 keeps the rotary rows alive from late_small (src/schedule.py line 61) to rope_tables (line 84). At AC 35264 its 12*64*2 = 1536 bytes would start where w_hid starts, and w_hid takes 3*512*2 = 3072 bytes. The feed_forward at line 70 would then write w_hid over the loaded rows. The grep shows no second load of n_csn before rope_tables, so the tensor_copy at src/wan/rope.py line 7 should read bytes last written through w_hid.

~~~diff
--- a/src/wan/plan.py
+++ b/src/wan/plan.py
@@ -32,7 +32,7 @@
     ("n_bckv", [1, 384], BF16, "CK", 8544),
     ("n_wn", [128, 6, 64], BF16, "AC", 29888),
     ("n_ng", [128, 8, 6, 64], BF16, "W2", 18432),
-    ("n_csn", [128, 12, 64], BF16, "W1", 64512),
+    ("n_csn", [128, 12, 64], BF16, "AC", 35264),
     ("n_dup", [128, 12, 128], BF16, "W2", 24576),
     ("n_cs", [128, 2, 768], BF16, "WM", 24576),
     ("n_kq", [128, 1792], BF16, "WM", 0),
~~~

Bad read: the build should pass, then the simulator should stop at src/wan/rope.py line 7, the dve copy from n_csn, with an uninitialized or potentially conflicting message that likely names w_hid; no race detector name should appear.

~~~text
tile_stack_loftr_wavlm_wan.py: 37 modules, 1867 lines
E   concourse.bass_interp.WorkerFailure: Worker process crashed during simulation: 1 (exit code 1), 2 (exit code 1), 3 (exit code 1), 4 (exit code 1), 5 (exit code 1), 6 (exit code 1), 7 (exit code 1), 8 (exit code 1)
E   Worker 1 raised RuntimeError: Attempt to read data for sbuf tensor timed_kernel/n_csn_233 (id: 146) accessed memory that's potentially conflicting with
E     - timed_kernel/w_hid_172 (debug: Some(OpDebugInfo(OpDebugInfoData { op_name: None, tensorizer_id: None, filename: Some("tile_stack_loftr_wavlm_wan.py"), lineno: Some(25), bass_funcname: Some("common_arena__Arena.place"), kernel_name: Some("test_tile_stack_loftr_wavlm_wan:timed_kernel"), 
E    [len(self.mem_ids) = 185]
E   caused by RuntimeError: in instruction I-1840: OpDebugInfo(OpDebugInfoData { op_name: None, tensorizer_id: None, filename: Some("tile_stack_loftr_wavlm_wan.py"), lineno: Some(1132), bass_funcname: Some("wan_rope__tables"), kernel_name: Some("test_tile_stack_loftr_wavlm_wan:timed_kernel"), 
E   (The other workers' errors are in this exception's `raised`, and on stderr.)
1 failed
~~~

## Why

The change loads n_csn in late_small (src/schedule.py line 61), before wavlm.feed_forward (line 70), while rope_tables reads it at line 84. In src/wan/plan.py the tile moves to W1 64512, away from w_hid, which src/wavlm/plan.py places at AC 35264. The changed kernel passed. With n_csn alone put back at AC 35264, worker 1 stopped in wan_rope__tables: its read of n_csn hit bytes last written through w_hid. This isolates the placement of n_csn; the runs do not isolate the split norms, the rope waits on pool and dve, the fold waits or the moved quiet gather.

In these runs n_csn failed where feed_forward wrote w_hid over its bytes between load and read, and held where its bytes lay elsewhere or, as before the change, its load was traced after that write.

Read before the verdict: src/common/lanes.py:1-49, src/schedule.py:1-80, src/wan/plan.py:1-72, src/wavlm/plan.py:1-38, src/loftr/plan.py:1-37, src/wan/layer.py:1-80, src/wan/qkv.py:1-66, src/common/norms.py:1-35, src/wavlm/close.py:1-44, src/loftr/front.py:80-120.
